# Will this change to a Trainium2 kernel pass its check?

The kernel runs 3 model parts in a row (gte, moonl, ernie) on the 8 cores of one Trainium2 chip. It is written with Tile and Bass and kept as a source tree under src/, which a build step joins into one file. The check builds it, runs it in the instruction-level simulator with the race detector on, and compares the outputs with a reference. The source before the change passes.

## The change

~~~diff
--- a/src/common/consts.py
+++ b/src/common/consts.py
@@ -1,11 +1,11 @@
 import numpy as np
 from src.common.arena import CONST, CONST_END, stack
 from src.common.isa import BF, F32, P
-from src.common.stream import load
 BIG = -float(2**100)
 ROWS = {"gte_g_a": (0, 6), "gte_b_a": (6, 6), "gte_g_m": (12, 6), "gte_b_m": (18, 6), "moonl_g_a": (24, 8), "moonl_g_m": (32, 8),
         "moonl_g_c": (40, 2), "ernie_g_a": (42, 8), "ernie_g_m": (50, 8)}
 NROWS = 58
+PARAMS = 13
 PLAN = stack(
     CONST, CONST_END,
     ("id_f", (P, P), F32), ("id", (P, P), BF), ("ones", (P, P), BF), ("mask_f", (P, P), F32), ("mask", (P, P), BF), ("swap_f", (P, P), F32),
@@ -32,11 +32,14 @@
         pair = "o (%s d) -> o x h d"
         nc.scalar.dma_start(row[:, 0:128].rearrange(pair % "x h", h=2, x=2), bias[:, 0:128].rearrange(pair % "h x", h=2, x=2)).then_inc(s.par_in, 16)
         nc.scalar.dma_start(row[:, 128:192], bias[:, 128:192]).then_inc(s.par_in, 16)
-def sp_loads(k):
-    c, ins = k.c, k.ins
-    out = [load(f"par{j % 3}", c.par_rows[row : row + n, :], ins[name][:].rearrange("(t p) -> t p", p=P)) for j, (name, (row, n)) in enumerate(ROWS.items())]
-    out += [load("ecs", c.ecs_rows[:, 64 * j : 64 * j + 64], ins[f"ernie_{n}"][:, :]) for j, n in enumerate(("cos", "sin"))]
-    return out + [load(n, getattr(c, n)[:], k.tables[n][:, :]) for n in ("mask_f", "swap_f")]
+def pool_loads(k):
+    c, ins, s = k.c, k.ins, k.s
+    moves = [(c.par_rows[row : row + n, :], ins[name][:].rearrange("(t p) -> t p", p=P)) for name, (row, n) in ROWS.items()]
+    moves += [(c.ecs_rows[:, 64 * j : 64 * j + 64], ins[f"ernie_{n}"][:, :]) for j, n in enumerate(("cos", "sin"))]
+    moves += [(getattr(c, n)[:], k.tables[n][:, :]) for n in ("mask_f", "swap_f")]
+    for dst, src in moves:
+        k.nc.gpsimd.dma_start(dst, src).then_inc(s.prm, 16)
+    assert len(moves) == PARAMS
 def pool(k):
     nc, c, s = k.nc, k.c, k.s
     nc.gpsimd.memset(c.zero[:], 0.0)
--- a/src/common/params.py
+++ b/src/common/params.py
@@ -1,9 +1,7 @@
-from src.common.consts import NROWS
-from src.common.stream import landed
+from src.common.consts import NROWS, PARAMS
 def pe(k):
     pe, c, s = k.nc.tensor, k.c, k.s
-    for j in range(3):
-        landed(k, pe, f"par{j}")
+    pe.wait_ge(s.prm, 16 * PARAMS)
     pe.wait_ge(s.dg, 8)
     pe.transpose(k.bank.bf(2, NROWS), c.par_rows[:], c.id[:NROWS, :NROWS]).then_inc(s.pcp, 1)
     pe.wait_ge(s.pcd, 1)
@@ -12,9 +10,8 @@
     last.then_inc(s.pcp, 1)
 def dve(k):
     dve, c, s = k.nc.vector, k.c, k.s
-    landed(k, dve, "ecs")
+    dve.wait_ge(s.prm, 16 * PARAMS)
     dve.tensor_copy(c.ecs_rep[:], c.ecs_rows[:].rearrange("p (j e) -> p j e", j=2).unsqueeze(3).to_broadcast([1, 2, 64, 2])).then_inc(s.pcd, 1)
-    landed(k, dve, "mask_f")
     dve.tensor_copy(c.mask[:], c.mask_f[:]).then_inc(s.pcd, 1)
     dve.wait_ge(s.pcp, 1)
     dve.tensor_copy(c.par[:], k.bank.bf(2, NROWS)).then_inc(s.pcd, 1)
--- a/src/common/sems.py
+++ b/src/common/sems.py
@@ -1,7 +1,7 @@
 from types import SimpleNamespace
 RING = 12
 NAMES = (
-    "boot", "par_in", "par", "cs4", "wh", "xp", "xt_d", "xt_a", "csp", "tab", "own", "ones", "pcp", "pcd",
+    "boot", "prm", "par_in", "par", "cs4", "wh", "xp", "xt_d", "xt_a", "csp", "tab", "own", "ones", "pcp", "pcd",
     "qk", "raw", "rp", "vp", "vv",
     "sm", "rd", "dg", "st", "p", "pv", "ls", "nm",
     "nz", "ns", "nc", "nq", "ng", "nl", "nr", "nt", "no",
--- a/src/gte/attn.py
+++ b/src/gte/attn.py
@@ -42,7 +42,6 @@
                            weights=lambda h, i: g.pT[:, h % 2, i, :], scale=SCALE, mx=g.mx, diag=g.diag, sums=sums, normal=normal)
 def pe(k, a):
     k.nc.tensor.wait_ge(k.s.rp, 30)
-    k.nc.tensor.wait_ge(k.s.own, 2)
     k.nc.tensor.wait_ge(k.s.vv, 3)
     k.nc.tensor.wait_ge(k.s.ones, 2)
     attention.pe(k, a)
--- a/src/gte/loads.py
+++ b/src/gte/loads.py
@@ -11,10 +11,11 @@
         out.append(load(f"w{n}", getattr(g, f"w{n}")[:], ins[f"gte_w_{n}"][:, :].rearrange("(p t) n -> p t n", p=128)))
     return out + [load("bv", g.bv[:], ins["gte_b_v"][:].partition_broadcast(128))]
 def own(k):
-    g, ins = k.g, k.ins
-    x = ins["gte_x"][:, :].rearrange("(j r) d -> r j d", r=8)[bass.ds(k.pid, 1)]
-    out = [load("xo", g.xo[0:64, :], x[:, 16:80, :].squeeze(0)), load("xo", g.xo[64:80, :], x[:, 0:16, :].squeeze(0))]
-    wo = ins["gte_w_o"][:, :].rearrange("(g x) d -> x g d", x=192)
+    g, x = k.g, k.ins["gte_x"][:, :].rearrange("(j r) d -> r j d", r=8)[bass.ds(k.pid, 1)]
+    return [load("xo", g.xo[0:64, :], x[:, 16:80, :].squeeze(0)), load("xo", g.xo[64:80, :], x[:, 0:16, :].squeeze(0))]
+def out_w(k):
+    g, wo = k.g, k.ins["gte_w_o"][:, :].rearrange("(g x) d -> x g d", x=192)
+    out = []
     for j in range(0, 4, 2):
         out += [load("gwo", g.woA[:, j : j + 2], wo[0:128, j : j + 2]), load("gwo", g.woB[64:128, j : j + 2], wo[128:192, j : j + 2])]
     return out
--- a/src/gte/turn.py
+++ b/src/gte/turn.py
@@ -39,7 +39,7 @@
 def pe_own(k):
     pe, g, s = k.nc.tensor, k.g, k.s
     landed(k, pe, "xo")
-    pe.wait_ge(s.vv, 3)
+    pe.wait_ge(s.dg, 8)
     for t in range(6):
         last = pe.transpose(k.bank.bf(3, 480)[:, 80 * t : 80 * t + 80], g.xo[:, t * 128 : t * 128 + 128], k.c.id[:80, :80])
     last.then_inc(s.own, 1)
--- a/src/schedule.py
+++ b/src/schedule.py
@@ -31,7 +31,7 @@
     land = [(k.g.land0, 12, 80), (k.m.land1, 16, 64)]
     clear = [stream.load("land", dst[:].rearrange("p r n -> p (r n)").rearrange("p (x n) -> p x n", n=512),
                          k.c.zero[:rows].unsqueeze(1).to_broadcast([rows, n, 512])) for dst, n, rows in land]
-    items = g_loads.gate_w(k) + m_loads.queries(k) + [gate(s.ones, 1)] + clear
+    items = g_loads.own(k) + m_loads.queries(k) + [gate(s.ones, 1)] + clear
     items += [gate(s.nm, 3)] + g_loads.up_w(k)
     items += [gate(s.no, 1)] + g_loads.down_w(k) + m_loads.latent(k) + m_loads.out_w(k)[:4]
     items += [gate(s.pt, 1), gate(s.up, 4)] + m_loads.out_w(k)[4:] + m_loads.gate_w(k)
@@ -42,13 +42,12 @@
     return items
 def sp(k):
     nc, s = k.nc, k.s
-    first = g_loads.inputs(k)
+    first = g_loads.inputs(k) + g_loads.out_w(k) + g_loads.gate_w(k)
     stream.issue(k, first, window=sems.RING)
     k.pid = nc.sync.partition_id()
-    small, rest = g_loads.own(k) + consts.sp_loads(k), loads(k)
-    k.at = stream.places(first + small + rest)
-    stream.issue(k, small, len(first), window=sems.RING)
-    stream.issue(k, rest, len(first + small))
+    rest = loads(k)
+    k.at = stream.places(first + rest)
+    stream.issue(k, rest, len(first))
     for arrived, n, done in ((s.l0, 2, s.done0), (s.l1, 4, s.done1)):
         nc.sync.wait_ge(s.rw, n)
         nc.sync.wait_ge(arrived, FIRST_GOT)
@@ -56,6 +55,7 @@
 def pool(k):
     nc, s = k.nc, k.s
     consts.pool(k)
+    consts.pool_loads(k)
     g_turn.pool(k)
     g_qkv.pool(k)
     g_attn.pool(k)
@@ -80,8 +80,8 @@
     k.pid_pe = k.nc.tensor.partition_id()
     g_turn.pe(k)
     g_qkv.pe(k)
+    g_attn.pe(k, k.ga)
     g_turn.pe_own(k)
-    g_attn.pe(k, k.ga)
     params.pe(k)
     g_oproj.pe(k)
     g_mlp.pe(k)
@@ -103,8 +103,8 @@
     k.nc.scalar.preload_act_table_set("natural_log_exp_and_others")
     g_turn.act(k)
     g_qkv.act(k)
+    attention.act(k, k.ga)
     g_turn.act_own(k)
-    attention.act(k, k.ga)
     g_oproj.act(k)
     g_mlp.act(k)
     m_inp.act(k)
~~~

## Review

The diff moves act_own and pe_own behind attention, changes the wait in pe_own from s.vv 3 to s.dg 8, and drops the wait on s.own in attention. This look at src/gte/turn.py asks what bank, tiles and semaphores both sides of the own transposes use.

~~~text
$ cat -n src/gte/turn.py | sed -n '1,80p'
1	from src.common.isa import ALU, spread
2	from src.common.stream import landed
3	from src.gte.loads import ORDER
4	def pieces(tile):
5	    t = (128 * tile - 128) % 640
6	    out, row = [], 0
7	    while row < 128:
8	        n = min(128 - row, 320 - (t + row) % 320)
9	        out.append((row, n, (t + row) // 320, (t + row) % 320 // 8))
10	        row += n
11	    return out
12	def place(engine_copy, dst, src, tile):
13	    for row, n, half, j in pieces(tile):
14	        out = dst[:, :, 320 * half : 320 * half + 320].rearrange("p t (r j) -> p t r j", r=8)[..., j : j + n // 8]
15	        last = engine_copy(out, src[:, :, row : row + n].rearrange("p t (j r) -> p t r j", r=8))
16	    return last
17	def x_bank(k, n):
18	    return k.bank.bf(n % 2, 768).rearrange("p (t n) -> p t n", t=6)
19	def table_bank(k, j):
20	    return k.bank.bf(2 + j, 640)
21	def pe(k):
22	    pe, g, s = k.nc.tensor, k.g, k.s
23	    pe.wait_ge(s.boot, 17)
24	    for n, tile in enumerate(ORDER):
25	        landed(k, pe, f"x{tile}")
26	        if n >= 2:
27	            pe.wait_ge(s.xt_a if n % 2 else s.xt_d, n // 2)
28	        for t in range(6):
29	            last = pe.transpose(x_bank(k, n)[:, t, :], g.x[:, tile, t::6], k.c.id[:])
30	        last.then_inc(s.xp, 1)
31	    pe.wait_ge(s.par_in, 64)
32	    pe.transpose(k.bank.bf(4, 2), k.c.b_rows[:, 0:128], k.c.id[:2, :2])
33	    pe.transpose(k.bank.bf(4, 2, rows=(0, 64), at=2), k.c.b_rows[:, 128:192], k.c.id[:2, :2]).then_inc(s.csp, 1)
34	    pe.wait_ge(s.cs4, 3)
35	    for j in range(2):
36	        for tile in range(5):
37	            last = pe.transpose(table_bank(k, j)[:, 128 * tile : 128 * tile + 128], g.cs4[:, tile, j, :], k.c.id[:])
38	        last.then_inc(s.csp, 1)
39	def pe_own(k):
40	    pe, g, s = k.nc.tensor, k.g, k.s
41	    landed(k, pe, "xo")
42	    pe.wait_ge(s.vv, 3)
43	    for t in range(6):
44	        last = pe.transpose(k.bank.bf(3, 480)[:, 80 * t : 80 * t + 80], g.xo[:, t * 128 : t * 128 + 128], k.c.id[:80, :80])
45	    last.then_inc(s.own, 1)
46	def evacuate(k, engine_copy, engine, n, sem):
47	    engine.wait_ge(k.s.xp, n + 1)
48	    place(engine_copy, k.g.xT[:], x_bank(k, n), ORDER[n]).then_inc(sem, 1)
49	def table(k, engine_copy, engine, j, dst):
50	    engine.wait_ge(k.s.csp, j + 2)
51	    for tile in range(5):
52	        last = place(engine_copy, dst[:].unsqueeze(1), table_bank(k, j)[:, 128 * tile : 128 * tile + 128].unsqueeze(1), tile)
53	    last.then_inc(k.s.tab, 1)
54	def dve(k):
55	    nc, c, s = k.nc, k.c, k.s
56	    nc.vector.wait_ge(s.boot, 16)
57	    nc.vector.tensor_copy(c.id[:], c.id_f[:]).then_inc(s.boot, 1)
58	    for j in range(2):
59	        for q in range(4):
60	            nc.vector.memset(c.pick[32 * q : 32 * q + 32, j : j + 1], float(q % 2 == j))
61	    for n in (0, 2):
62	        evacuate(k, nc.vector.tensor_copy, nc.vector, n, s.xt_d)
63	    nc.vector.wait_ge(s.csp, 1)
64	    nc.vector.tensor_copy(c.qkb[:, 0:2], k.bank.bf(4, 2))
65	    nc.vector.tensor_copy(c.qkb[0:64, 2:4], k.bank.bf(4, 2, rows=(0, 64), at=2)).then_inc(s.par, 1)
66	    evacuate(k, nc.vector.tensor_copy, nc.vector, 4, s.xt_d)
67	    table(k, nc.vector.tensor_copy, nc.vector, 0, k.g.cosT)
68	def act(k):
69	    nc, s = k.nc, k.s
70	    for n in (1, 3):
71	        evacuate(k, nc.scalar.copy, nc.scalar, n, s.xt_a)
72	    table(k, nc.scalar.copy, nc.scalar, 1, k.g.sinT)
73	def act_own(k):
74	    k.nc.scalar.wait_ge(k.s.own, 1)
75	    k.nc.scalar.copy(k.g.xoT[:].rearrange("p t n -> p (t n)"), k.bank.bf(3, 480)).then_inc(k.s.own, 1)
76	def pool(k):
77	    nc, g, s = k.nc, k.g, k.s
78	    rows = lambda j: g.cs4[:, :, j].rearrange("p t (h d) -> p t h d", h=4)
79	    landed(k, nc.gpsimd, "cos")
80	    nc.gpsimd.tensor_copy(rows(0), spread(g.cs[:, 0], 2, 4)).then_inc(s.cs4, 1)
~~~

That look answered: pe_own writes bank 3 and reads g.xo, and act_own copies bank 3 to g.xoT, signalling s.own. The diff calls both and params in src/schedule.py. The question there: what order do the queues run in?

~~~text
$ cat -n src/schedule.py | sed -n '1,80p'
1	from types import SimpleNamespace
2	from src.common import arena, attention, consts, params, sems, stream
3	from src.common.exchange import FIRST_GOT, SENT
4	from src.ernie import attn as e_attn
5	from src.ernie import keys as e_keys
6	from src.ernie import loads as e_loads
7	from src.ernie import mlp as e_mlp
8	from src.ernie import oproj as e_oproj
9	from src.ernie import plan as e_plan
10	from src.ernie import qkv as e_qkv
11	from src.gte import attn as g_attn
12	from src.gte import loads as g_loads
13	from src.gte import mlp as g_mlp
14	from src.gte import oproj as g_oproj
15	from src.gte import plan as g_plan
16	from src.gte import qkv as g_qkv
17	from src.gte import rows as g_rows
18	from src.gte import turn as g_turn
19	from src.moonl import attn as m_attn
20	from src.moonl import inp as m_inp
21	from src.moonl import lift as m_lift
22	from src.moonl import loads as m_loads
23	from src.moonl import mlp as m_mlp
24	from src.moonl import oproj as m_oproj
25	from src.moonl import plan as m_plan
26	from src.moonl import proj as m_proj
27	from src.moonl import reorder as m_reorder
28	from src.moonl import rows as m_rows
29	def loads(k):
30	    s, gate = k.s, stream.gate
31	    land = [(k.g.land0, 12, 80), (k.m.land1, 16, 64)]
32	    clear = [stream.load("land", dst[:].rearrange("p r n -> p (r n)").rearrange("p (x n) -> p x n", n=512),
33	                         k.c.zero[:rows].unsqueeze(1).to_broadcast([rows, n, 512])) for dst, n, rows in land]
34	    items = g_loads.gate_w(k) + m_loads.queries(k) + [gate(s.ones, 1)] + clear
35	    items += [gate(s.nm, 3)] + g_loads.up_w(k)
36	    items += [gate(s.no, 1)] + g_loads.down_w(k) + m_loads.latent(k) + m_loads.out_w(k)[:4]
37	    items += [gate(s.pt, 1), gate(s.up, 4)] + m_loads.out_w(k)[4:] + m_loads.gate_w(k)
38	    items += [gate(s.rq, 6), gate(s.qx, 1)] + m_loads.up_w(k)[:5]
39	    items += [gate(s.nm, 5)] + m_loads.up_w(k)[5:]
40	    items += [gate(s.no, 5)] + m_loads.down_w(k) + e_loads.keys(k)
41	    items += [gate(s.pt, 2)] + e_loads.proj(k) + e_loads.values(k) + e_loads.out_w(k) + e_loads.mlp_w(k)
42	    return items
43	def sp(k):
44	    nc, s = k.nc, k.s
45	    first = g_loads.inputs(k)
46	    stream.issue(k, first, window=sems.RING)
47	    k.pid = nc.sync.partition_id()
48	    small, rest = g_loads.own(k) + consts.sp_loads(k), loads(k)
49	    k.at = stream.places(first + small + rest)
50	    stream.issue(k, small, len(first), window=sems.RING)
51	    stream.issue(k, rest, len(first + small))
52	    for arrived, n, done in ((s.l0, 2, s.done0), (s.l1, 4, s.done1)):
53	        nc.sync.wait_ge(s.rw, n)
54	        nc.sync.wait_ge(arrived, FIRST_GOT)
55	        nc.sync.nop().then_inc(done, 1)
56	def pool(k):
57	    nc, s = k.nc, k.s
58	    consts.pool(k)
59	    g_turn.pool(k)
60	    g_qkv.pool(k)
61	    g_attn.pool(k)
62	    g_oproj.pool(k)
63	    m_inp.pool(k)
64	    for t in range(8):
65	        m_reorder.pool(k, t)
66	    g_mlp.pool(k)
67	    stream.landed(k, nc.gpsimd, "land")
68	    m_proj.pool(k)
69	    m_lift.pool(k)
70	    g_rows.pool(k)
71	    e_mlp.clear(k)
72	    m_attn.pool(k)
73	    m_oproj.pool(k)
74	    m_mlp.pool(k)
75	    e_oproj.pool(k)
76	    m_rows.pool(k)
77	    e_mlp.pool(k)
78	    nc.gpsimd.wait_ge(s.sent, 18 * SENT)
79	def pe(k):
80	    k.pid_pe = k.nc.tensor.partition_id()
~~~

The diff also rewrites src/common/params.py to wait on s.prm. The question there: which bank and tiles does the parameter transpose use, and which signals order it after bank readers?

~~~text
$ cat -n src/common/params.py | sed -n '1,40p'
1	from src.common.consts import NROWS
2	from src.common.stream import landed
3	def pe(k):
4	    pe, c, s = k.nc.tensor, k.c, k.s
5	    for j in range(3):
6	        landed(k, pe, f"par{j}")
7	    pe.wait_ge(s.dg, 8)
8	    pe.transpose(k.bank.bf(2, NROWS), c.par_rows[:], c.id[:NROWS, :NROWS]).then_inc(s.pcp, 1)
9	    pe.wait_ge(s.pcd, 1)
10	    for j in range(2):
11	        last = pe.matmul(k.bank.f32(3, 1, at=j), c.ecs_rep[0:1, j].rearrange("p e x -> p (e x)"), c.ones[0:1, 0:1], start=True, stop=True)
12	    last.then_inc(s.pcp, 1)
13	def dve(k):
14	    dve, c, s = k.nc.vector, k.c, k.s
15	    landed(k, dve, "ecs")
16	    dve.tensor_copy(c.ecs_rep[:], c.ecs_rows[:].rearrange("p (j e) -> p j e", j=2).unsqueeze(3).to_broadcast([1, 2, 64, 2])).then_inc(s.pcd, 1)
17	    landed(k, dve, "mask_f")
18	    dve.tensor_copy(c.mask[:], c.mask_f[:]).then_inc(s.pcd, 1)
19	    dve.wait_ge(s.pcp, 1)
20	    dve.tensor_copy(c.par[:], k.bank.bf(2, NROWS)).then_inc(s.pcd, 1)
21	    dve.wait_ge(s.pcp, 2)
22	    dve.tensor_copy(c.ecs[:], k.bank.f32(3, 2)).then_inc(s.pcd, 1)
~~~

The looks answered: params.pe writes bank 3 at line 11 after waits on dg 8 and pcd 1, while act_own reads bank 3. Hazards named: that overwrite without a wait on own 2; early weight loads over live tiles; ring or gate blocking; pool queue order; readers of s.own, xoT and s.dg. This look asks: who counts and waits on own, dg, pcd and pcp?

~~~text
$ grep -rnE '\.(own|dg|pcd|pcp|diag_sem)\b|xoT|dg=|params\.|act_own|pe_own' src
src/gte/turn.py:39:def pe_own(k):
src/gte/turn.py:45:    last.then_inc(s.own, 1)
src/gte/turn.py:73:def act_own(k):
src/gte/turn.py:74:    k.nc.scalar.wait_ge(k.s.own, 1)
src/gte/turn.py:75:    k.nc.scalar.copy(k.g.xoT[:].rearrange("p t n -> p (t n)"), k.bank.bf(3, 480)).then_inc(k.s.own, 1)
src/gte/attn.py:45:    k.nc.tensor.wait_ge(k.s.own, 2)
src/gte/plan.py:3:KEEP = stack(LAND, LAND + 16 * KB, ("land0", (80, 8, 768), BF), ("recvA", (P, 320), BF), ("recvB", (P, 320), BF), ("xo", (80, 768), BF), ("xoT", (P, 6, 80), BF))
src/gte/oproj.py:27:    dve.wait_ge(s.own, 2)
src/gte/oproj.py:29:    norms.ln_dve_sum(k, 0, out(k), g.xoT[:], g.zb[:], g.z[:])
src/ernie/attn.py:26:        pe.matmul(bank(k, part), k.c.ones[:COLS, :], spread(e.dg[:], 1, n), start=False, stop=True, skip_group_check=True).then_inc(s.emp, 1)
src/ernie/attn.py:27:    pe.matmul(new, k.c.ones[:COLS, :], e.dg[:], start=False, stop=True, skip_group_check=True).then_inc(s.emp, 1)
src/ernie/attn.py:56:    dve.tensor_scalar(e.dg[:], k.c.id[:COLS, :COLS], e.m3[:], -1.0, op0=ALU.mult, op1=ALU.mult).then_inc(s.em, 1)
src/moonl/oproj.py:13:    pe.wait_ge(s.dg, 16)
src/schedule.py:48:    small, rest = g_loads.own(k) + consts.sp_loads(k), loads(k)
src/schedule.py:83:    g_turn.pe_own(k)
src/schedule.py:85:    params.pe(k)
src/schedule.py:106:    g_turn.act_own(k)
src/schedule.py:125:    params.dve(k)
src/common/params.py:7:    pe.wait_ge(s.dg, 8)
src/common/params.py:8:    pe.transpose(k.bank.bf(2, NROWS), c.par_rows[:], c.id[:NROWS, :NROWS]).then_inc(s.pcp, 1)
src/common/params.py:9:    pe.wait_ge(s.pcd, 1)
src/common/params.py:12:    last.then_inc(s.pcp, 1)
src/common/params.py:16:    dve.tensor_copy(c.ecs_rep[:], c.ecs_rows[:].rearrange("p (j e) -> p j e", j=2).unsqueeze(3).to_broadcast([1, 2, 64, 2])).then_inc(s.pcd, 1)
src/common/params.py:18:    dve.tensor_copy(c.mask[:], c.mask_f[:]).then_inc(s.pcd, 1)
src/common/params.py:19:    dve.wait_ge(s.pcp, 1)
src/common/params.py:20:    dve.tensor_copy(c.par[:], k.bank.bf(2, NROWS)).then_inc(s.pcd, 1)
src/common/params.py:21:    dve.wait_ge(s.pcp, 2)
src/common/params.py:22:    dve.tensor_copy(c.ecs[:], k.bank.f32(3, 2)).then_inc(s.pcd, 1)
src/common/attention.py:6:            pe.wait_ge(s.dg, a.m0 + n - a.slots + 1)
src/common/attention.py:24:                pe.wait_ge(s.dg, a.m0 + tiles[-1] + 1)
src/common/attention.py:54:        dve.tensor_scalar(a.diag[:rows, n, :rows], k.c.id[:rows, :rows], a.mx[:rows, n : n + 1], -1.0, op0=ALU.mult, op1=ALU.mult).then_inc(s.dg, 1)
src/build.py:67:        self.own = bound(n for n in self.tree.body if n not in self.drop)
src/build.py:71:        if name in self.own:
src/build.py:93:            if not local(n.id) and (n.id in self.own or n.id in self.names):
src/build.py:110:        if isinstance(n, (ast.FunctionDef, ast.AsyncFunctionDef, ast.ClassDef)) and not local(n.name) and n.name in self.own:
~~~

The grep showed waits on own in src: act_own line 74, attn.py line 45, which the diff removes, and oproj.py line 27 on the vector engine; none stands in params.pe. Its list of callers pointed to src/schedule.py 83 to 125. The question here: does anything stand between act_own and params in each engine's order?

~~~text
$ cat -n src/schedule.py | sed -n '79,136p'
79	def pe(k):
80	    k.pid_pe = k.nc.tensor.partition_id()
81	    g_turn.pe(k)
82	    g_qkv.pe(k)
83	    g_turn.pe_own(k)
84	    g_attn.pe(k, k.ga)
85	    params.pe(k)
86	    g_oproj.pe(k)
87	    g_mlp.pe(k)
88	    m_inp.pe(k)
89	    m_proj.pe(k)
90	    g_rows.pe(k)
91	    m_lift.pe(k)
92	    m_attn.pe(k, k.ma)
93	    m_oproj.pe(k)
94	    m_mlp.pe(k, lambda g: [e_keys.pe(k, n) for n in range(3 * g, 3 * g + 3)])
95	    e_qkv.pe(k)
96	    e_attn.pe(k)
97	    m_rows.pe(k)
98	    e_oproj.pe(k)
99	    e_mlp.pe(k)
100	    e_mlp.finish_pe(k)
101	def act(k):
102	    consts.act_loads(k)
103	    k.nc.scalar.preload_act_table_set("natural_log_exp_and_others")
104	    g_turn.act(k)
105	    g_qkv.act(k)
106	    g_turn.act_own(k)
107	    attention.act(k, k.ga)
108	    g_oproj.act(k)
109	    g_mlp.act(k)
110	    m_inp.act(k)
111	    m_proj.act(k)
112	    m_lift.act(k)
113	    attention.act(k, k.ma)
114	    m_oproj.act(k)
115	    m_mlp.act(k, lambda g: [e_keys.take(k, n) for n in range(3 * g, 3 * g + 3) if n % 2])
116	    e_qkv.act(k)
117	    e_attn.act(k)
118	    e_oproj.act(k)
119	    e_mlp.act(k)
120	def dve(k):
121	    k.pid_dve = k.nc.vector.partition_id()
122	    g_turn.dve(k)
123	    g_qkv.dve(k)
124	    attention.dve(k, k.ga)
125	    params.dve(k)
126	    g_oproj.dve(k)
127	    g_mlp.dve(k, lambda g: [m_reorder.dve(k, t) for t in (2 * g, 2 * g + 1)])
128	    m_inp.dve(k)
129	    m_proj.dve(k)
130	    g_rows.dve(k)
131	    m_lift.dve(k)
132	    attention.dve(k, k.ma)
133	    m_oproj.dve(k)
134	    m_mlp.dve(k, lambda g: [e_keys.take(k, n) for n in range(3 * g, 3 * g + 3) if n % 2 == 0])
135	    e_qkv.dve(k)
136	    e_attn.dve(k)
~~~

The grep showed dg incremented at src/common/attention.py line 54 and awaited at lines 6 and 24. The question here: which waits end the attention scores, sums and outputs, and does the scalar engine's last work come after dg reaches 8?

~~~text
$ cat -n src/common/attention.py | sed -n '1,80p'
1	from src.common.isa import ACT, ALU, AX
2	def pe(k, a):
3	    pe, s = k.nc.tensor, k.s
4	    def score(n):
5	        if n >= a.slots:
6	            pe.wait_ge(s.dg, a.m0 + n - a.slots + 1)
7	        a.scores(n).then_inc(s.sm, 1)
8	    def mix(h, i):
9	        if i == 0 and h >= 2:
10	            pe.wait_ge(s.nm, a.h0 + h - 1)
11	        pe.wait_ge(s.p, a.t0 + a.t * h + i + 1)
12	        last = a.values(h, i)
13	        if i == a.t - 1:
14	            last.then_inc(s.pv, 1)
15	    for n in a.tiles[0]:
16	        score(n)
17	    for h, tiles in enumerate(a.tiles):
18	        ahead = a.tiles[h + 1] if h + 1 < len(a.tiles) else ()
19	        for i in range(a.t):
20	            n = a.t * h + i
21	            if n >= 2:
22	                pe.wait_ge(s.p, a.t0 + n - 1)
23	            if i == 0:
24	                pe.wait_ge(s.dg, a.m0 + tiles[-1] + 1)
25	            a.scores_t(h, i).then_inc(s.st, 1)
26	            if i < len(ahead):
27	                score(ahead[i])
28	            if i:
29	                mix(h, i - 1)
30	        mix(h, a.t - 1)
31	def act(k, a):
32	    act, s = k.nc.scalar, k.s
33	    def normal(h):
34	        sums, recip = a.sums(h)
35	        act.wait_ge(s.pv, a.h0 + h + 1)
36	        act.activation(recip, sums, ACT.Ln).then_inc(s.ls, 1)
37	        act.wait_ge(s.ls, 2 * (a.h0 + h) + 1)
38	        act.activation(recip, recip, ACT.Exp, scale=-1.0).then_inc(s.ls, 1)
39	    for h in range(len(a.tiles)):
40	        for i in range(a.t):
41	            act.wait_ge(s.st, a.t0 + a.t * h + i + 1)
42	            act.activation(a.weights(h, i), a.bank_t(h, i), ACT.Exp, scale=a.scale).then_inc(s.p, 1)
43	            if h and i == 1:
44	                normal(h - 1)
45	    normal(len(a.tiles) - 1)
46	def dve(k, a):
47	    dve, s = k.nc.vector, k.s
48	    def maxima(n):
49	        ps = a.bank_m(n)
50	        rows = ps.shape[0]
51	        dve.wait_ge(s.sm, a.m0 + n + 1)
52	        dve.tensor_reduce(a.mx[:rows, n : n + 1], ps, axis=AX.X, op=ALU.max).then_inc(s.rd, 1)
53	        dve.wait_ge(s.rd, a.m0 + n + 1)
54	        dve.tensor_scalar(a.diag[:rows, n, :rows], k.c.id[:rows, :rows], a.mx[:rows, n : n + 1], -1.0, op0=ALU.mult, op1=ALU.mult).then_inc(s.dg, 1)
55	    def normal(h):
56	        dve.wait_ge(s.ls, 2 * (a.h0 + h) + 2)
57	        for out, mixed, recip in a.normal(h):
58	            last = dve.tensor_tensor(out, mixed, recip, op=ALU.mult)
59	        last.then_inc(s.nm, 1)
60	    for h, tiles in enumerate(a.tiles):
61	        for n in tiles:
62	            maxima(n)
63	        if h >= 2:
64	            normal(h - 2)
65	    for h in range(max(0, len(a.tiles) - 2), len(a.tiles)):
66	        normal(h)
~~~

The diff edits src/gte/attn.py by dropping the wait on own 2. The question here: which banks does the gte attention give to the scores, transposes and outputs, and does bank 3 stay free of readers and writers once dg has reached 8?

~~~text
$ cat -n src/gte/attn.py | sed -n '1,60p'
1	from types import SimpleNamespace
2	from src.common import attention, exchange
3	from src.gte.config import SCALE, TILES
4	DIAG = (((0, 0, 0, 128), (128, 1, 0, 128), (256, 2, 0, 64)), ((0, 2, 64, 64), (64, 3, 0, 128), (192, 4, 0, 128)), ((0, 5, 0, 128), (128, 6, 0, 128), (256, 7, 0, 64)))
5	def describe(k):
6	    nc, g = k.nc, k.g
7	    def queries(h):
8	        return g.qB[:] if h == 2 else g.qm[:, 320 * h : 320 * h + 320]
9	    def keys(h):
10	        return g.kB if h == 2 else g.kA
11	    def bank_m(n):
12	        return k.bank.f32(2 * (n % 2), 640, rows=(0, 64 if n == 7 else 128))
13	    def bank_t(h, i):
14	        return k.bank.f32(4 + (5 * h + i) % 2, 320)
15	    def scores(n):
16	        q = g.qm[:, 128 * n : 128 * n + 128] if n < 5 else g.qB[:, 128 * (n - 5) : min(320, 128 * (n - 4))]
17	        for cols in (slice(0, 512), slice(512, 640)):
18	            last = nc.tensor.matmul(bank_m(n)[:, cols], q, keys(n // 5 * 2)[:, cols], start=True, stop=True)
19	        return last
20	    def scores_t(h, i):
21	        st = bank_t(h, i)
22	        nc.tensor.matmul(st, keys(h)[:, 128 * i : 128 * i + 128], queries(h), start=True, stop=False)
23	        for j, (first, n, row, rows) in enumerate(DIAG[h]):
24	            on = slice(row, row + rows)
25	            last = nc.tensor.matmul(st[:, first : first + rows], k.c.ones[on, :], g.diag[on, n, on], start=False, stop=j == 2)
26	        return last
27	    def bank_v(h):
28	        return k.bank.f32(6 + h % 2, 320)
29	    def values(h, i):
30	        at = max(0, 128 * h - 64)
31	        return nc.tensor.matmul(bank_v(h), g.v[:, i, at : at + 128], g.pT[:, h % 2, i, :], start=i == 0, stop=i == 4)
32	    def sums(h):
33	        mix, ones = (slice(64, 128), slice(0, 64)) if h else (slice(0, 64), slice(64, 128))
34	        return bank_v(h)[ones, :], g.rc[mix, h % 2, :]
35	    def normal(h):
36	        mix = slice(64, 128) if h else slice(0, 64)
37	        out, mixed, recip = (g.mixB if h == 2 else g.mixA)[mix, :], bank_v(h)[mix, :], g.rc[mix, h % 2, :]
38	        if h != 1:
39	            return [(out, mixed, recip)]
40	        return [(out[:, 256:320], mixed[:, 0:64], recip[:, 0:64]), (out[:, 0:256], mixed[:, 64:320], recip[:, 64:320])]
41	    return SimpleNamespace(tiles=TILES, t=5, slots=2, m0=0, t0=0, h0=0, scores=scores, scores_t=scores_t, values=values, bank_m=bank_m, bank_t=bank_t,
42	                           weights=lambda h, i: g.pT[:, h % 2, i, :], scale=SCALE, mx=g.mx, diag=g.diag, sums=sums, normal=normal)
43	def pe(k, a):
44	    k.nc.tensor.wait_ge(k.s.rp, 30)
45	    k.nc.tensor.wait_ge(k.s.own, 2)
46	    k.nc.tensor.wait_ge(k.s.vv, 3)
47	    k.nc.tensor.wait_ge(k.s.ones, 2)
48	    attention.pe(k, a)
49	def pool(k):
50	    g, s = k.g, k.s
51	    pattern = "R p (S n) -> S p (R n)"
52	    k.nc.gpsimd.wait_ge(s.nm, 2)
53	    exchange.to_all(k, g.recvA[:], g.mixA[:], s.xa, "rearrange", pattern, n=40)
54	    k.nc.gpsimd.wait_ge(s.nm, 3)
55	    exchange.to_all(k, g.recvB[64:128, :], g.mixB[64:128, :], s.xb, "rearrange", pattern, n=40)
~~~

The diff moves gate_w, out_w and own between parts of one queue, each made of loads. The question in src/common/stream.py: how do a load's slot, its window wait and landed depend on a place in the list, and can a gated item now block an earlier reader?

~~~text
$ cat -n src/common/stream.py | sed -n '1,60p'
1	from src.common.sems import RING
2	WINDOW = 4
3	def load(name, dst, src):
4	    return (name, dst, src)
5	def gate(sem, count):
6	    return (None, sem, count)
7	def places(items):
8	    at = {}
9	    for i, (name, _, _) in enumerate(x for x in items if x[0]):
10	        at.setdefault(name, []).append(i)
11	    return at
12	def issue(k, items, i=0, window=WINDOW):
13	    sp, ring = k.nc.sync, k.s.ring
14	    for name, a, b in items:
15	        if name is None:
16	            sp.wait_ge(a, b)
17	            continue
18	        for j in (i - RING, i - window):
19	            if j >= 0 and (j == i - window or window < RING):
20	                sp.wait_ge(ring[j % RING], 16 * (j // RING + 1))
21	        sp.dma_start(a, b).then_inc(ring[i % RING], 16)
22	        i += 1
23	def landed(k, engine, name):
24	    for i in k.at[name][-RING:]:
25	        engine.wait_ge(k.s.ring[i % RING], 16 * (i // RING + 1))
26	def rows(name, dst, src, tiles, step):
27	    view = src[:, :].rearrange("(t p) n -> p t n", p=128)
28	    return [load(name, dst[:, t : min(t + step, tiles)], view[:, t : min(t + step, tiles)]) for t in range(0, tiles, step)]
~~~

Attention line 54 signals dg before normal, bank_m covers banks 2 and 3 for odd n, and neither the score waits nor params.pe wait on own 2; bank 3's exclusive use is open. stream.py showed position-based ring counts. Since gte/plan.py places the tiles, the question here: where lie woA, woB, gate weights and xo?

~~~text
$ cat -n src/gte/plan.py | sed -n '1,50p'
1	from src.common.arena import ACTS, ACTS_END, KB, LAND, W0, W1, W2, W3, stack
2	from src.common.isa import BF, F32, P
3	KEEP = stack(LAND, LAND + 16 * KB, ("land0", (80, 8, 768), BF), ("recvA", (P, 320), BF), ("recvB", (P, 320), BF), ("xo", (80, 768), BF), ("xoT", (P, 6, 80), BF))
4	MLP = stack(W0, W1, ("wg", (P, 6, 1536), BF), ("wu", (P, 6, 1536), BF))
5	WO = stack(W1, W2, ("woA", (P, 4, 768), BF), ("woB", (P, 4, 768), BF))
6	WD = stack(W3 - 18 * KB, W3, ("wd", (P, 12, 768), BF))
7	IN = stack(
8	    W2, W3,
9	    ("x", (P, 5, 768), BF), ("cs", (P, 2, 5, 32), BF), ("cs4", (P, 5, 2, 128), BF), ("wq", (P, 6, 192), BF), ("wk", (P, 6, 192), BF), ("wv", (P, 6, 192), BF),
10	    ("wqh", (P, 6, 128), BF), ("wkh", (P, 6, 128), BF), ("bv", (P, 192), BF), ("xT", (P, 6, 640), BF), ("cosT", (P, 640), BF), ("sinT", (P, 640), BF),
11	)
12	ATT = stack(
13	    ACTS, ACTS_END,
14	    ("mixA", (P, 320), BF), ("mixB", (P, 320), BF), ("rawA", (P, 960), BF), ("rawB", (64, 960), BF), ("qA", (P, 320), BF), ("qm", (P, 640), BF), ("qB", (64, 320), BF), ("kA", (P, 640), BF), ("kB", (64, 640), BF), ("t", (P, 4, 320), BF),
15	    ("v", (P, 5, 320), BF), ("pT", (P, 2, 5, 320), BF), ("diag", (P, 8, 128), BF), ("mx", (P, 8), F32), ("rc", (P, 2, 320), F32),
16	)
17	ACT = stack(
18	    ACTS + 1280, ACTS_END,
19	    ("y0T", (P, 6, 80), BF), ("rows", (80, 768), BF), ("zb", (P, 6, 80), BF), ("z", (P, 6, 80), F32), ("c", (P, 6, 80), F32), ("xg", (P, 6, 80), F32), ("sq", (P, 6, 80), BF),
20	    ("rs", (P, 80), F32), ("x1", (P, 6, 80), F32), ("x1T", (P, 2, 6, 80), BF), ("act", (P, 2, 480), F32), ("hid", (P, 12, 160), BF), ("part", (P, 480), BF),
21	    ("recv", (P, 480), BF), ("u", (P, 480), F32),
22	)
23	PLAN = {**KEEP, **MLP, **WO, **WD, **IN, **ATT, **ACT}
~~~

The diff edits src/gte/loads.py to split own and out_w and brings gate_w forward. The question here: what does the input list hold, how many loads does each function return, and which tiles do they fill?

~~~text
$ cat -n src/gte/loads.py | sed -n '1,40p'
1	from concourse import bass
2	from src.common.stream import load, rows
3	ORDER = (1, 2, 3, 4, 0)
4	def inputs(k):
5	    g, ins = k.g, k.ins
6	    x = ins["gte_x"][:, :].rearrange("(k p) d -> p k d", p=128)
7	    out = [load(f"x{tile}", g.x[:, tile, :], x[:, tile, :]) for tile in ORDER]
8	    for j, n in enumerate(("cos", "sin")):
9	        out.append(load(n, g.cs[:, j], ins[f"gte_{n}"][:, :].rearrange("(k p) d -> p k d", p=128)))
10	    for n in "kqv":
11	        out.append(load(f"w{n}", getattr(g, f"w{n}")[:], ins[f"gte_w_{n}"][:, :].rearrange("(p t) n -> p t n", p=128)))
12	    return out + [load("bv", g.bv[:], ins["gte_b_v"][:].partition_broadcast(128))]
13	def own(k):
14	    g, ins = k.g, k.ins
15	    x = ins["gte_x"][:, :].rearrange("(j r) d -> r j d", r=8)[bass.ds(k.pid, 1)]
16	    out = [load("xo", g.xo[0:64, :], x[:, 16:80, :].squeeze(0)), load("xo", g.xo[64:80, :], x[:, 0:16, :].squeeze(0))]
17	    wo = ins["gte_w_o"][:, :].rearrange("(g x) d -> x g d", x=192)
18	    for j in range(0, 4, 2):
19	        out += [load("gwo", g.woA[:, j : j + 2], wo[0:128, j : j + 2]), load("gwo", g.woB[64:128, j : j + 2], wo[128:192, j : j + 2])]
20	    return out
21	def gate_w(k):
22	    return rows("gwg", k.g.wg, k.ins["gte_w_gate"], 6, 1)
23	def up_w(k):
24	    return rows("gwu", k.g.wu, k.ins["gte_w_up"], 6, 1)
25	def down_w(k):
26	    return rows("gwd", k.g.wd, k.ins["gte_w_down"], 12, 2)
~~~

The diff edits src/common/consts.py, adding thirteen Pool DMAs after consts.pool. The question here: does consts.pool write any tile they fill, does it signal boot and ones without waiting on a load, and how many entries make up PARAMS?

~~~text
$ cat -n src/common/consts.py | sed -n '1,62p'
1	import numpy as np
2	from src.common.arena import CONST, CONST_END, stack
3	from src.common.isa import BF, F32, P
4	from src.common.stream import load
5	BIG = -float(2**100)
6	ROWS = {"gte_g_a": (0, 6), "gte_b_a": (6, 6), "gte_g_m": (12, 6), "gte_b_m": (18, 6), "moonl_g_a": (24, 8), "moonl_g_m": (32, 8),
7	        "moonl_g_c": (40, 2), "ernie_g_a": (42, 8), "ernie_g_m": (50, 8)}
8	NROWS = 58
9	PLAN = stack(
10	    CONST, CONST_END,
11	    ("id_f", (P, P), F32), ("id", (P, P), BF), ("ones", (P, P), BF), ("mask_f", (P, P), F32), ("mask", (P, P), BF), ("swap_f", (P, P), F32),
12	    ("b_rows", (2, 192), BF), ("qkb", (P, 4), F32), ("pick", (P, 2), F32), ("par_rows", (NROWS, P), BF), ("par", (P, NROWS), F32), ("ecs_rows", (1, 128), BF), ("ecs_rep", (1, 2, 64, 2), BF), ("ecs", (P, 2), F32), ("eps", (P, 2), F32), ("zero", (P, 512), BF),
13	)
14	def tables(nc):
15	    r, i = np.divmod(np.arange(P), 16)
16	    token = 8 * i + r
17	    mask = np.where(token[:, None] >= token[None, :], 0.0, BIG).astype(np.float32)
18	    swap = np.zeros((P, P), np.float32)
19	    even = np.arange(0, P, 2)
20	    swap[even + 1, even] = -1.0
21	    swap[even, even + 1] = 1.0
22	    return {"id_f": nc.inline_tensor(np.eye(P, dtype=np.float32), "id_tab"), "mask_f": nc.inline_tensor(mask, "mask_tab"),
23	            "swap_f": nc.inline_tensor(swap, "swap_tab")}
24	def col(k, name):
25	    row, n = ROWS[name]
26	    return k.c.par[:, row : row + n]
27	def act_loads(k):
28	    nc, c, ins, s = k.nc, k.c, k.ins, k.s
29	    nc.scalar.dma_start(c.id_f[:], k.tables["id_f"][:, :]).then_inc(s.boot, 16)
30	    for j, n in enumerate("qk"):
31	        row, bias = c.b_rows[j : j + 1, :], ins[f"gte_b_{n}"][:].unsqueeze(0)
32	        pair = "o (%s d) -> o x h d"
33	        nc.scalar.dma_start(row[:, 0:128].rearrange(pair % "x h", h=2, x=2), bias[:, 0:128].rearrange(pair % "h x", h=2, x=2)).then_inc(s.par_in, 16)
34	        nc.scalar.dma_start(row[:, 128:192], bias[:, 128:192]).then_inc(s.par_in, 16)
35	def sp_loads(k):
36	    c, ins = k.c, k.ins
37	    out = [load(f"par{j % 3}", c.par_rows[row : row + n, :], ins[name][:].rearrange("(t p) -> t p", p=P)) for j, (name, (row, n)) in enumerate(ROWS.items())]
38	    out += [load("ecs", c.ecs_rows[:, 64 * j : 64 * j + 64], ins[f"ernie_{n}"][:, :]) for j, n in enumerate(("cos", "sin"))]
39	    return out + [load(n, getattr(c, n)[:], k.tables[n][:, :]) for n in ("mask_f", "swap_f")]
40	def pool(k):
41	    nc, c, s = k.nc, k.c, k.s
42	    nc.gpsimd.memset(c.zero[:], 0.0)
43	    nc.gpsimd.memset(c.eps[:, 0:1], 1e-5)
44	    nc.gpsimd.memset(c.eps[:, 1:2], 1e-6)
45	    nc.gpsimd.memset(c.ones[:], 1.0).then_inc(s.ones, 1)
~~~

params.py line 11 and turn.py line 75 name bank 3 through k.bank with different types, f32 and bf. The question in src/: where are bf and f32 defined?

~~~text
$ grep -rnE 'def (bf|f32|bank)|class .*[Bb]ank|k\.bank =|bank=|psum|PSUM|^ARENA|LAND =|KEEP|GTE_|s\.(cs4|ones|boot)\b' src
src/gte/turn.py:23:    pe.wait_ge(s.boot, 17)
src/gte/turn.py:34:    pe.wait_ge(s.cs4, 3)
src/gte/turn.py:56:    nc.vector.wait_ge(s.boot, 16)
src/gte/turn.py:57:    nc.vector.tensor_copy(c.id[:], c.id_f[:]).then_inc(s.boot, 1)
src/gte/turn.py:80:    nc.gpsimd.tensor_copy(rows(0), spread(g.cs[:, 0], 2, 4)).then_inc(s.cs4, 1)
src/gte/turn.py:82:    nc.gpsimd.tensor_copy(rows(1)[:, :, 0:2], spread(g.cs[:, 1], 2, 2)).then_inc(s.cs4, 1)
src/gte/turn.py:83:    nc.gpsimd.tensor_scalar(rows(1)[:, :, 2:4], spread(g.cs[:, 1], 2, 2), -1.0, None, op0=ALU.mult).then_inc(s.cs4, 1)
src/gte/attn.py:11:    def bank_m(n):
src/gte/attn.py:13:    def bank_t(h, i):
src/gte/attn.py:27:    def bank_v(h):
src/gte/attn.py:47:    k.nc.tensor.wait_ge(k.s.ones, 2)
src/gte/plan.py:3:KEEP = stack(LAND, LAND + 16 * KB, ("land0", (80, 8, 768), BF), ("recvA", (P, 320), BF), ("recvB", (P, 320), BF), ("xo", (80, 768), BF), ("xoT", (P, 6, 80), BF))
src/gte/plan.py:23:PLAN = {**KEEP, **MLP, **WO, **WD, **IN, **ATT, **ACT}
src/gte/qkv.py:92:    pool.memset(g.v[:].rearrange("p t (h d) -> p t h d", d=64)[:, :, 1::2], 1.0).then_inc(s.ones, 1)
src/ernie/mlp.py:41:    k.nc.gpsimd.memset(k.e.x2A[:, 1:8, :], 0.0).then_inc(k.s.ones, 1)
src/ernie/mlp.py:42:    k.nc.gpsimd.memset(k.e.parts[:, 1:8, :], 0.0).then_inc(k.s.ones, 1)
src/ernie/mlp.py:43:    k.nc.gpsimd.wait_ge(k.s.ones, 5)
src/ernie/attn.py:5:def bank(k, part):
src/ernie/plan.py:4:LATER = moonl.KEEP["latA"][0]
src/ernie/plan.py:5:KEEP = {**stack(LATER, LATER + 2 * KB, ("h2A", (P, 8, 24), BF), ("x2A", (P, 8, 24), F32)), **stack(LATER + 2 * KB, LATER + 5 * KB, ("parts", (P, 8, 192), BF))}
src/ernie/plan.py:18:PLAN = {**KEEP, **CACHE, **TURNED, **PROJ, **MLP, **ACTS}
src/ernie/keys.py:4:def bank(k, g):
src/moonl/attn.py:8:    def bank_m(n):
src/moonl/attn.py:10:    def bank_t(h, b):
src/moonl/attn.py:24:    def bank_v(h):
src/moonl/attn.py:44:    pe.wait_ge(s.ones, 3)
src/moonl/plan.py:3:KEEP = stack(LAND + 16 * KB, LAND_END, ("land1", (64, 8, 1024), BF), ("latA", (P, 8, 2, 64), BF), ("krA", (96, 8, 64), BF), ("qA", (96, 8, 128), BF))
src/moonl/plan.py:22:PLAN = {**KEEP, **MLP, **OUT, **IN, **ATT, **ACT, **LATE}
src/moonl/lift.py:39:    pool.memset(m.mv[:, :, 64:128], 1.0).then_inc(s.ones, 1)
src/moonl/lift.py:40:    pool.wait_ge(s.ones, 3)
src/schedule.py:34:    items = g_loads.gate_w(k) + m_loads.queries(k) + [gate(s.ones, 1)] + clear
src/schedule.py:143:    k = SimpleNamespace(tc=tc, nc=nc, ins=ins, outs=outs, s=sems.make(tc), bank=arena.Banks(nc), tables=consts.tables(nc))
src/common/arena.py:21:class Banks:
src/common/arena.py:23:        self.all = nc.alloc_psum_tensor("banks", [P, 8 * BANK], F32)
src/common/arena.py:24:    def f32(self, bank, cols, rows=(0, P), at=0):
src/common/arena.py:26:    def bf(self, bank, cols, rows=(0, P), at=0):
src/common/consts.py:29:    nc.scalar.dma_start(c.id_f[:], k.tables["id_f"][:, :]).then_inc(s.boot, 16)
src/common/consts.py:45:    nc.gpsimd.memset(c.ones[:], 1.0).then_inc(s.ones, 1)
src/common/norms.py:12:def ln_pe(k, ln, rms, zb, sq, psum):
src/common/norms.py:16:    colsum(nc, psum[0], k.c.ones[:], zb, tiles).then_inc(s.ns, 1)
(49 lines in all)
~~~

The last looks answered: wg, woA, woB and the input tiles start in separate plans at W0, W1 and W2, where inputs end at W3; consts.pool writes zero, eps and ones, not the thirteen Pool targets; Banks starts at arena.py 21, with the bodies of f32 and bf unprinted. Bank 3's copy at turn.py 75 has lost its guard. What does the check report?

## Verdict

1. The change moves pe_own and act_own behind gte attention, drops the Tensor engine's wait on own 2 (gte/attn.py 45), and moves the parameter loads to Pool.
2. Before, that wait put the Scalar copy of bank 3 to xoT (turn.py 75) ahead of attention, hence ahead of the matmul into bank 3 at params.py 11.
3. Now the Tensor engine issues the own transposes into bank 3, waits for prm, dg 8 and pcd 1, and overwrites bank 3. The pcd 1 signal comes from the Vector engine after normal(2), which waits for ls 6 (attention.py 56). The Scalar engine gives ls 6 before act_own, so pcd 1 does not imply the copy is done. The remaining wait on own 2, oproj.py 27, is on Vector after params.dve, too late. The bf(3, 480) read and f32(3, 1, at=j) write likely share the bank's first bytes; the bodies of f32 and bf in arena.py were not read.
4. Scores in banks 2 and 3 (attn.py 12) are closed for pe_own by dg 8, since line 54 of attention.py follows the reduce.
5. Thirteen loads (9 + 2 + 2) meet prm at 16 * 13, and each wait asks for that full count. The plans at W0, W1 and W2 separate the early weights from the inputs by name; W values and other models' tiles there stay open, weighed as unlikely.
6. xo is loaded before the first gate, so a blocked queue is unlikely. The unordered access to bank 3 weighs most and likely fires.

Forecast: data race.

## The check

~~~text
tile_stack_gte_moonl_ernie.py: 42 modules, 1621 lines
E   concourse.bass_interp.WorkerRaceCondition: Worker process crashed during simulation: 1 (exit code 1), 2 (exit code 1), 3 (exit code 1), 4 (exit code 1), 5 (exit code 1), 6 (exit code 1), 7 (exit code 1), 8 (exit code 1)
E   Worker 1 raised bass_rust.PsumBankConflict: PSUM bank conflict (core 0): PE WRITE(banks) and the earlier Activation READ(banks) both use PSUM bank 3, partitions 0-31, and nothing orders them: the earlier instruction is Activation instruction #41 and engine PE is only synchronized with Activation instructions through #40. Two engines may not access one 2048-byte PSUM bank within the same 32-partition quadrant at the same time, reads included and whether or not their bytes overlap (here partitions 0-127 on Activation and 0-127 on PE): the bank is one single-ported RAM per partition and the hardware does not arbitrate. On trn2 the NEFF runs to completion and NRT reports TRAINIUM_NC_ERROR_TYPE_PSUM_COLLISION (NRT_EXEC_COMPLETED_WITH_ERR, code 1004), a colliding read can return corrupted data and a colliding Activation or DVE write is mostly dropped; measured for every pairing of a PE write, an Activation read or write and a DVE read or write in one block, clean across quadrants and across banks. Order the two with a semaphore wait, or put them on different banks. (neuron-cc's schedul
E   Prior Instruction I-5975 : ACT TensorCopy wait:S[own]>=1 out=[dt.bfloat16@timed_kernel/xoT_114_set:[[480, 128], [1, 480]]] in=[dt.bfloat16@banks_set+3072:[[8192, 128], [1, 480]]]  update:S[own]++1 layer=timed_kernel
E   Current Instruction I-4264 :  PE Matmult wait:S[pcd]>=1 out=[dt.float32@banks_set+1536:[[4096, 128], [1, 1]]] in=[dt.bfloat16@timed_kernel/ones_96_set:[[128, 1], [1, 1]], dt.bfloat16@timed_kernel/ecs_rep_106_set:[[256, 1], [1, 128]]] start_tensor_calc=True stop_tensor_calc=True tile_size=(32, 128) tile_position=(0, 0)  layer=timed_kernel
E   Prior READ AP: PhysicalAccessPattern(ap=[[8192, 128], [1, 480]], offset=3072, dtype=dt.bfloat16, dynamic_ap_info=None, memref='banks', memsetref='banks_set', shape_register=None, bass_ap=None)
E   Current WRITE AP: PhysicalAccessPattern(ap=[[4096, 128], [1, 1]], offset=1536, dtype=dt.float32, dynamic_ap_info=None, memref='banks', memsetref='banks_set', shape_register=None, bass_ap=None)
E   Prior Instruction Traceback:
E     File "test_sim_stack_gte_moonl_ernie.py", line 1161, in test_tile_stack_gte_moonl_ernie
E       _rtest()
E     File "test_sim_stack_gte_moonl_ernie.py", line 867, in test_tile_stack_gte_moonl_ernie
E       _ret = tile_stack_gte_moonl_ernie_kernel(tc, ins, outs)
E     File "src/main.py:6, in tile_stack_gte_moonl_ernie_kernel
E       schedule__run(tc, ins, outs)
E     File "src/schedule.py:148, in schedule__run
E       program(k)
E     File "src/schedule.py:107, in schedule__act
E       gte_turn__act_own(k)
E     File "src/gte/turn.py:75, in gte_turn__act_own
E       k.nc.scalar.copy(k.g.xoT[:].rearrange("p t n -> p (t n)"), k.bank.bf(3, 480)).then_inc(k.s.own, 1)
E   Current Instruction Traceback:
E     File "test_sim_stack_gte_moonl_ernie.py", line 1161, in test_tile_stack_gte_moonl_ernie
E       _rtest()
E     File "test_sim_stack_gte_moonl_ernie.py", line 867, in test_tile_stack_gte_moonl_ernie
E       _ret = tile_stack_gte_moonl_ernie_kernel(tc, ins, outs)
E     File "src/main.py:6, in tile_stack_gte_moonl_ernie_kernel
E       schedule__run(tc, ins, outs)
E     File "src/schedule.py:148, in schedule__run
E       program(k)
E     File "src/schedule.py:85, in schedule__pe
E       common_params__pe(k)
E     File "src/common/params.py:9, in common_params__pe
E       last = pe.matmul(k.bank.f32(3, 1, at=j), c.ecs_rep[0:1, j].rearrange("p e x -> p (e x)"), c.ones[0:1, 0:1], start=True, stop=True)
E   (The other workers' errors are in this exception's `raised`, and on stderr.)
1 failed
~~~

## Finding the cause

The check named the conflict: the Tensor engine's write in params.pe and the Scalar read of bank 3 at turn.py 75, unordered. The changed src/common/params.py is now in place. The question here: at which line between the transpose and the matmul into bank 3 can a wait on own 2 stand?

~~~text
$ cat -n src/common/params.py | sed -n '1,20p'
1	from src.common.consts import NROWS, PARAMS
2	def pe(k):
3	    pe, c, s = k.nc.tensor, k.c, k.s
4	    pe.wait_ge(s.prm, 16 * PARAMS)
5	    pe.wait_ge(s.dg, 8)
6	    pe.transpose(k.bank.bf(2, NROWS), c.par_rows[:], c.id[:NROWS, :NROWS]).then_inc(s.pcp, 1)
7	    pe.wait_ge(s.pcd, 1)
8	    for j in range(2):
9	        last = pe.matmul(k.bank.f32(3, 1, at=j), c.ecs_rep[0:1, j].rearrange("p e x -> p (e x)"), c.ones[0:1, 0:1], start=True, stop=True)
10	    last.then_inc(s.pcp, 1)
11	def dve(k):
12	    dve, c, s = k.nc.vector, k.c, k.s
13	    dve.wait_ge(s.prm, 16 * PARAMS)
14	    dve.tensor_copy(c.ecs_rep[:], c.ecs_rows[:].rearrange("p (j e) -> p j e", j=2).unsqueeze(3).to_broadcast([1, 2, 64, 2])).then_inc(s.pcd, 1)
15	    dve.tensor_copy(c.mask[:], c.mask_f[:]).then_inc(s.pcd, 1)
16	    dve.wait_ge(s.pcp, 1)
17	    dve.tensor_copy(c.par[:], k.bank.bf(2, NROWS)).then_inc(s.pcd, 1)
18	    dve.wait_ge(s.pcp, 2)
19	    dve.tensor_copy(c.ecs[:], k.bank.f32(3, 2)).then_inc(s.pcd, 1)
~~~

The earlier grep pointed to src/gte/oproj.py line 27, where the Vector engine waits for own 2 before xoT. The question here: what do the engines of this part wait on, and could a wait of the Tensor engine on own 2 close a cycle?

~~~text
$ cat -n src/gte/oproj.py | sed -n '1,50p'
1	from src.common import exchange, norms
2	from src.common.consts import col
3	from src.common.exchange import GOT
4	from src.common.stream import landed
5	def out(k):
6	    return k.bank.f32(0, 480).rearrange("p (t n) -> p t n", t=6)
7	def sums(k, bank):
8	    return k.bank.f32(bank, 80), k.bank.f32(bank, 80, at=80)
9	def pe(k):
10	    pe, g, s = k.nc.tensor, k.g, k.s
11	    landed(k, pe, "gwo")
12	    pe.wait_ge(s.xa, GOT)
13	    for m in range(6):
14	        for j in range(4):
15	            pe.matmul(out(k)[:, m, :], g.woA[:, j, m * 128 : m * 128 + 128], g.recvA[:, j * 80 : j * 80 + 80], start=m == 0 and j == 0, stop=False)
16	    pe.wait_ge(s.xb, GOT)
17	    for m in range(6):
18	        for j in range(4):
19	            last = pe.matmul(out(k)[:, m, :], g.woB[64:128, j, m * 128 : m * 128 + 128], g.recvB[64:128, j * 80 : j * 80 + 80], start=False, stop=m == 5 and j == 3)
20	    last.then_inc(s.op, 1)
21	    norms.ln_pe(k, 0, 0, g.zb[:], g.sq[:], sums(k, 1))
22	def act(k):
23	    g = k.g
24	    norms.ln_act(k, 0, 0, g.c[:], g.sq[:], g.rs[:], sums(k, 1), k.c.eps[:, 0:1])
25	def dve(k):
26	    dve, g, s = k.nc.vector, k.g, k.s
27	    dve.wait_ge(s.own, 2)
28	    dve.wait_ge(s.op, 1)
29	    norms.ln_dve_sum(k, 0, out(k), g.xoT[:], g.zb[:], g.z[:])
30	    norms.ln_dve(k, 0, 0, g.z[:], g.c[:], g.xg[:], g.rs[:], sums(k, 1), col(k, "gte_b_a"), (g.x1T[:, 0], g.x1[:]))
31	def pool(k):
32	    g, s = k.g, k.s
33	    norms.ln_pool(k, 0, 0, g.c[:], g.xg[:], col(k, "gte_g_a"))
34	    k.nc.gpsimd.wait_ge(s.no, 1)
35	    exchange.to_partner(k, g.x1T[:, 1], g.x1T[:, 0], s.xx1)
~~~

The looks answered: a wait on own 2 fits beside params.py line 7. It closes no visible cycle: act_own needs own 1 from pe_own, and the Scalar attention ahead of it needs st and pv from the Tensor attention, both issued before params.pe. Does the check accept this order?

The message names bank 3: the Tensor matmul of params.pe (changed params.py line 9) writes it while the Scalar copy of act_own (turn.py line 75) may still read it. The change placed pe_own and act_own after attention and removed the wait on own 2 from gte/attn.py, which had kept the Tensor engine behind that copy. In params.pe the waits are prm 208, dg 8 and pcd 1. The last comes from the Vector engine, whose normal(2) needs ls 6, given by Scalar just before act_own, so the copy to xoT can still be running. The removed line 45 of gte/attn.py, together with the reordering in schedule.py, set it off. A wait on own 2 before the matmul restores the order and keeps attention early.

~~~diff
--- a/src/common/params.py
+++ b/src/common/params.py
@@ -4,6 +4,7 @@
     pe.wait_ge(s.prm, 16 * PARAMS)
     pe.wait_ge(s.dg, 8)
     pe.transpose(k.bank.bf(2, NROWS), c.par_rows[:], c.id[:NROWS, :NROWS]).then_inc(s.pcp, 1)
+    pe.wait_ge(s.own, 2)
     pe.wait_ge(s.pcd, 1)
     for j in range(2):
         last = pe.matmul(k.bank.f32(3, 1, at=j), c.ecs_rep[0:1, j].rearrange("p e x -> p (e x)"), c.ones[0:1, 0:1], start=True, stop=True)
~~~

The conflict on bank 3 should go away, because own reaches 2 when the Scalar copy completes. No deadlock is expected, since everything act_own waits for is issued ahead of params.pe. The check likely passes; the weights loaded earlier remain the largest unread risk.

~~~text
tile_stack_gte_moonl_ernie.py: 42 modules, 1622 lines
Relative error of output 0 in the simulator: 3.659e-03
Relative error of output 1 in the simulator: 6.453e-03
Relative error of output 2 in the simulator: 8.099e-03
1 passed
~~~

## Why

The Scalar copy in act_own (src/gte/turn.py line 75) reads bank 3 into xoT, and the Tensor matmul in params.pe (src/common/params.py) writes bank 3. The Tensor wait on own 2 in src/gte/attn.py stood between them. The change removed it and moved both halves of the own turn behind attention. The signal pcd 1 follows Vector work that waits for ls 6, which Scalar gives before act_own, so it says nothing of the copy. The failing run named this pair as a PsumBankConflict. With only a Tensor wait on own 2 added before the matmul, the check passed.

In these runs, the bank 3 write in params.pe held where the Tensor engine had waited for own 2 before it, and failed where no such wait came before it.

Read before the verdict: src/gte/turn.py:1-80, src/schedule.py:1-80, src/common/params.py:1-40, src/schedule.py:79-136, src/common/attention.py:1-80, src/gte/attn.py:1-60, src/common/stream.py:1-60, src/gte/plan.py:1-50, src/gte/loads.py:1-40, src/common/consts.py:1-62.
